# Will this change to a Trainium2 kernel pass its check?

The kernel runs 3 model parts in a row (w2v, aftf, olmo1) on the 8 cores of one Trainium2 chip. It is written with Tile and Bass and kept as a source tree under src/, which a build step joins into one file. The check builds it, runs it in the instruction-level simulator with the race detector on, and compares the outputs with a reference. The source before the change passes.

## The change

~~~diff
--- a/src/w2v/attend.py
+++ b/src/w2v/attend.py
@@ -8,26 +8,26 @@
 from src.w2v.qkv import Heads, Projection
 ENTER = [
     *(("C", 0), ("X", 0), ("N", 0, "p"), ("W", 0), ("C", 1), ("X", 1), ("N", 1, "a"), ("C", 2), ("X", 2), ("T", 0), ("C", 3), ("N", 2, "p"), ("X", 3)),
-    *(("T", 1), ("C", 4), ("B", 0, 2), ("W", 1), ("X", 4), ("Q", 0, 0, 0), ("N", 3, "p"), ("C", 5), ("Q", 0, 0, 1), ("K", 0, 0, 0), ("N", 4, "d")),
-    *(("K", 0, 0, 1), ("C", 6), ("T", 2), ("X", 5, 6), ("T", 3), ("W", 2), ("B", 2, 3), ("C", 7), ("V", 0, 0, 0), ("V", 0, 0, 1), ("T", 4), ("N", 5, "p")),
-    *(("N", 6, "d"), ("C", 8), ("L", 8), ("A",), ("X", 7, 8), ("Q", 0, 1, 0), ("C", 9), ("X", 9), ("Q", 0, 1, 1), ("N", 7, "p"), ("T", 6), ("K", 0, 1, 0)),
-    *(("K", 0, 1, 1), ("N", 9, "d"), ("T", 5), ("N", 8, "p"), ("T", 7)),
+    *(("T", 1), ("C", 4), ("W", 1), ("X", 4), ("T", 2), ("B", 0, 2), ("Q", 0, 0, 0), ("N", 3, "p"), ("C", 5), ("Q", 0, 0, 1), ("K", 0, 0, 0), ("N", 4, "d")),
+    *(("K", 0, 0, 1), ("C", 6), ("X", 5, 6), ("T", 3), ("T", 4), ("W", 2), ("B", 2, 3), ("C", 7), ("V", 0, 0, 0), ("V", 0, 0, 1), ("N", 5, "p"), ("N", 6, "d")),
+    *(("Q", 0, 1, 0), ("Q", 0, 1, 1), ("C", 8), ("L", 8), ("A",), ("X", 7, 8), ("K", 0, 1, 0), ("N", 7, "p"), ("K", 0, 1, 1), ("C", 9), ("X", 9), ("T", 6)),
+    *(("N", 9, "d"), ("T", 5), ("N", 8, "p")),
 ]
+M = ("M",)
 PROJECT = [
-    *(("M",), ("M",), ("V", 0, 1, 0), ("M",), ("M",), ("T", 8), ("M",), ("Q", 1, 0, 0), ("M",), ("M",), ("Q", 1, 0, 1), ("M",), ("M",), ("K", 1, 0, 0)),
-    *(("R", 0, 0), ("M",), ("M",), ("K", 1, 0, 1), ("E", 0, 0, 0), ("M",), ("M",), ("V", 0, 1, 1), ("M",), ("M",), ("T", 9), ("L", 2), ("E", 0, 0, 1)),
-    *(("M",), ("M",), ("V", 1, 0, 0), ("M",), ("M",), ("E", 0, 0, 2), ("Q", 1, 1, 0), ("M",), ("E", 0, 0, 3), ("Q", 1, 1, 1), ("K", 1, 1, 0), ("R", 0, 1)),
-    *(("E", 0, 0, 4), ("K", 1, 1, 1), ("V", 1, 0, 1)),
+    *(M, M, ("T", 7), M, M, ("T", 8), M, M, ("T", 9), ("L", 2), M, M, ("Q", 1, 0, 0), ("R", 0, 0), M, ("Q", 1, 0, 1), M, ("Z", 0, 0), M, ("K", 1, 0, 0), M),
+    *(("E", 0, 0, 0), M, ("K", 1, 0, 1), M, ("E", 0, 0, 1), M, ("V", 0, 1, 0), M, ("E", 0, 0, 2), M, ("V", 0, 1, 1), M, ("E", 0, 0, 3), M, ("Q", 1, 1, 0), M),
+    *(("Q", 1, 1, 1), ("R", 0, 1), ("E", 0, 0, 4), ("K", 1, 1, 0), ("Z", 0, 1), ("K", 1, 1, 1)),
 ]
 MIX_FIRST = [
-    *(("M",), ("M",), ("S", 0, 0), ("E", 0, 1, 0), ("M",), ("M",), ("M",), ("M",), ("S", 0, 1), ("E", 0, 1, 1), ("M",), ("M",), ("M",), ("M",)),
-    *(("V", 1, 1, 0), ("E", 0, 1, 2), ("F", 0, 0), ("M",), ("M",), ("V", 1, 1, 1), ("E", 0, 1, 3), ("F", 0, 1), ("R", 1, 0), ("M",), ("M",)),
-    *(("M",), ("M",), ("E", 0, 1, 4), ("M",), ("M",), ("S", 0, 2), ("E", 1, 0, 0), ("M",), ("M",)),
+    *(("E", 0, 1, 0), ("V", 1, 0, 0), M, M, ("V", 1, 0, 1), ("E", 0, 1, 1), M, M, ("S", 0, 0), M, M, ("E", 0, 1, 2), M, M, ("F", 0, 0), ("S", 0, 1), M, M),
+    *(("E", 0, 1, 3), M, M, ("R", 1, 0), ("V", 1, 1, 0), M, ("F", 0, 1), M, ("E", 0, 1, 4), ("Z", 1, 0), M, M, ("V", 1, 1, 1), M, M, ("S", 0, 2), ("E", 1, 0, 0)),
+    *(M, M),
 ]
 MIX_SECOND = [
-    *(("R", 1, 1), ("F", 0, 2), ("S", 0, 3), ("E", 1, 0, 1), ("F", 0, 3), ("S", 0, 4), ("E", 1, 0, 2), ("E", 1, 0, 3), ("F", 0, 4), ("E", 1, 0, 4)),
-    *(("E", 1, 1, 0), ("E", 1, 1, 1), ("S", 1, 0), ("E", 1, 1, 2), ("S", 1, 1), ("E", 1, 1, 3), ("F", 1, 0), ("S", 1, 2), ("E", 1, 1, 4), ("F", 1, 1)),
-    *(("F", 1, 2), ("S", 1, 3), ("S", 1, 4), ("F", 1, 3), ("F", 1, 4)),
+    *(("E", 1, 0, 1), ("R", 1, 1), ("F", 0, 2), ("S", 0, 3), ("E", 1, 0, 2), ("Z", 1, 1), ("F", 0, 3), ("S", 0, 4), ("E", 1, 0, 3), ("F", 0, 4)),
+    *(("E", 1, 0, 4), ("E", 1, 1, 0), ("E", 1, 1, 1), ("S", 1, 0), ("E", 1, 1, 2), ("S", 1, 1), ("F", 1, 0), ("E", 1, 1, 3), ("S", 1, 2), ("F", 1, 1)),
+    *(("E", 1, 1, 4), ("F", 1, 2), ("S", 1, 3), ("S", 1, 4), ("F", 1, 3), ("F", 1, 4)),
 ]
 def attend(env, more_loads, own):
     tables.switch(env, tables.LOGEXP)
@@ -57,7 +57,8 @@
         "K": lambda *at: proj.queries_or_keys(1, *at),
         "V": proj.values,
         "M": maxima.step,
-        "R": maxima.rows,
+        "R": maxima.turn,
+        "Z": maxima.place,
         "E": mixing.exponentials,
         "S": mixing.sums,
         "F": mixing.turn,
@@ -67,6 +68,7 @@
             steps[kind](*at)
     follow(ENTER)
     follow(PROJECT)
+    proj.last_bank()
     maxima.more_banks()
     follow(MIX_FIRST)
     mixing.more_banks()
--- a/src/w2v/maxima.py
+++ b/src/w2v/maxima.py
@@ -2,27 +2,28 @@
 from src.w2v.config import CHUNKS, E, HALF, HEADS, SEG, SEG_TILES, SEGS
 class Maxima:
     def __init__(self, env, space, heads):
-        self.env, self.heads = env, heads
+        self.env, self.heads, self.turned = env, heads, {}
         self.part = [space.tile([P, SEG_TILES, HEADS, 2], F32, f"max_part{s}") for s in range(SEGS)]
         self.minus = space.tile([P, SEG_TILES, P], BF16, "max_minus")
         self.ps = env.arena.banks((6, 7), [P, HALF], F32, "max_ps")
         env.nc.gpsimd.memset(self.minus[:], 0.0)
         self.units = [(s, i, c, h) for s in range(SEGS) for i in range(SEG_TILES) for c in range(2) for h in range(HEADS)]
     def more_banks(self):
-        self.ps = self.env.arena.banks((2, 3, 6, 7), [P, HALF], F32, "max_ps")
+        self.ps = self.env.arena.banks((6, 7, 2), [P, HALF], F32, "max_ps")
     def step(self):
         nc, (s, i, c, h) = self.env.nc, self.units.pop(0)
         ps, row, col = self.ps(), s * SEG + i * P, s * SEG + c * HALF
         nc.tensor.matmul(ps[:], self.heads.q[:, h, row : row + P], self.heads.k[:, h, col : col + HALF], start=True, stop=True)
         nc.vector.tensor_reduce(self.part[s][:, i, 1 - h, c : c + 1], ps[:], axis=AX.X, op=ALU.max)
-    def rows(self, s, c):
+    def turn(self, s, c):
         nc, (first, last) = self.env.nc, CHUNKS[s][c]
         nc.vector.tensor_reduce(self.minus[:, first:last, ::E], self.part[s][:, first:last], axis=AX.X, op=ALU.max, negate=True)
-        ps = self.env.arena.bank(5, [P, last - first, P], BF16, "max_turn")
+        ps = self.turned[s, c] = self.env.arena.bank(5, [P, last - first, P], BF16, "max_turn")
         for i in range(first, last):
             nc.tensor.transpose(ps[:, i - first, :], self.minus[:, i, :], self.env.consts.identity[:])
-        flat, cols = ps[:].rearrange("p t c -> p (t c)"), slice(s * SEG + first * P, s * SEG + last * P)
-        for h, copy in enumerate((nc.scalar.copy, nc.vector.tensor_copy)):
+    def place(self, s, c):
+        (first, last), flat = CHUNKS[s][c], self.turned.pop((s, c))[:].rearrange("p t c -> p (t c)")
+        for h in range(HEADS):
             o = self.heads.other(h)
-            copy(self.heads.q[o, h, cols], flat[o, :])
+            self.env.nc.vector.tensor_copy(self.heads.q[o, h, s * SEG + first * P : s * SEG + last * P], flat[o, :])
 
--- a/src/w2v/qkv.py
+++ b/src/w2v/qkv.py
@@ -1,7 +1,7 @@
 from src.common.base import ACT, ALU, BANK, BF16, F32, KT, P
 from src.common.stream import fetch, row_runs
 from src.w2v.config import CHUNKS, E, HEADS, SEG_TILES, TILES, TOKENS
-HOW = {(0, 0, 0): "act", (0, 0, 1): "pool", (0, 1, 0): "pool", (0, 1, 1): "pool", (1, 0, 0): "act", (1, 0, 1): "dve", (1, 1, 0): "act", (1, 1, 1): "dve"}
+HOW = {(0, 0, 0): "act", (0, 0, 1): "pool", (0, 1, 0): "pool", (0, 1, 1): "pool", (1, 0, 0): "act", (1, 0, 1): "act", (1, 1, 0): "act", (1, 1, 1): "dve"}
 class Heads:
     def __init__(self, env, space):
         nc = env.nc
@@ -40,6 +40,8 @@
         fetch(env, sems(), self.rows, biases, env.nc.scalar)
     def load(self, j, sem):
         fetch(self.env, sem, self.raw[j], [(self.raw[j][:], row_runs(self.env.ins[f"w2v_w_{'qkv'[j]}"]))])
+    def last_bank(self):
+        self.vps = self.env.arena.banks((3,), [P, BANK // P, P], F32, "v_ps")
     def gained(self, j):
         g = self.gain[:].unsqueeze(2).broadcast_to([P, KT, P])
         self.env.nc.gpsimd.tensor_tensor(self.w[j][:], self.raw[j][:], g, ALU.mult)
@@ -75,11 +77,12 @@
             nc.gpsimd.tensor_copy(dst[own(1), 1, cols], dst[own(1), 0, cols])
             nc.gpsimd.memset(dst[self.heads.extra(0), 0, cols], 0.0)
             return
-        nc.scalar.activation(dst[own(0), 0, cols], ps[own(0), :n], ACT.Identity, bias=bias[own(0), :])
-        if how == "act":
-            nc.scalar.activation(dst[own(1), 1, cols], ps[own(1), :n], ACT.Identity, bias=bias[own(1), :])
-        else:
-            nc.vector.tensor_scalar(dst[own(1), 1, cols], ps[own(1), :n], bias[own(1), :], None, ALU.add)
+        for h in range(HEADS):
+            to, src, b = dst[own(h), h, cols], ps[own(h), :n], bias[own(h), :]
+            if how == "act":
+                nc.scalar.activation(to, src, ACT.Identity, bias=b)
+            else:
+                nc.vector.tensor_scalar(to, src, b, None, ALU.add)
     def values(self, s, c, half):
         nc, heads = self.env.nc, self.heads
         first, last = (s * SEG_TILES + t for t in CHUNKS[s][c])
~~~

## Review

The diff reorders the step lists in src/w2v/attend.py, splits maxima.rows into turn and place, and calls proj.last_bank before maxima.more_banks. From the attend.py hunks: which objects are built, in which order, and when does mixing.more_banks run relative to the changed lists?

~~~text
$ cat -n src/w2v/attend.py | sed -n '1,80p'
1	from src.common import tables
2	from src.common.base import BF16, CORES, P
3	from src.common.warm import warm
4	from src.w2v.config import OWN
5	from src.w2v.entry import Entry
6	from src.w2v.maxima import Maxima
7	from src.w2v.mixing import Mixing
8	from src.w2v.qkv import Heads, Projection
9	ENTER = [
10	    *(("C", 0), ("X", 0), ("N", 0, "p"), ("W", 0), ("C", 1), ("X", 1), ("N", 1, "a"), ("C", 2), ("X", 2), ("T", 0), ("C", 3), ("N", 2, "p"), ("X", 3)),
11	    *(("T", 1), ("C", 4), ("B", 0, 2), ("W", 1), ("X", 4), ("Q", 0, 0, 0), ("N", 3, "p"), ("C", 5), ("Q", 0, 0, 1), ("K", 0, 0, 0), ("N", 4, "d")),
12	    *(("K", 0, 0, 1), ("C", 6), ("T", 2), ("X", 5, 6), ("T", 3), ("W", 2), ("B", 2, 3), ("C", 7), ("V", 0, 0, 0), ("V", 0, 0, 1), ("T", 4), ("N", 5, "p")),
13	    *(("N", 6, "d"), ("C", 8), ("L", 8), ("A",), ("X", 7, 8), ("Q", 0, 1, 0), ("C", 9), ("X", 9), ("Q", 0, 1, 1), ("N", 7, "p"), ("T", 6), ("K", 0, 1, 0)),
14	    *(("K", 0, 1, 1), ("N", 9, "d"), ("T", 5), ("N", 8, "p"), ("T", 7)),
15	]
16	PROJECT = [
17	    *(("M",), ("M",), ("V", 0, 1, 0), ("M",), ("M",), ("T", 8), ("M",), ("Q", 1, 0, 0), ("M",), ("M",), ("Q", 1, 0, 1), ("M",), ("M",), ("K", 1, 0, 0)),
18	    *(("R", 0, 0), ("M",), ("M",), ("K", 1, 0, 1), ("E", 0, 0, 0), ("M",), ("M",), ("V", 0, 1, 1), ("M",), ("M",), ("T", 9), ("L", 2), ("E", 0, 0, 1)),
19	    *(("M",), ("M",), ("V", 1, 0, 0), ("M",), ("M",), ("E", 0, 0, 2), ("Q", 1, 1, 0), ("M",), ("E", 0, 0, 3), ("Q", 1, 1, 1), ("K", 1, 1, 0), ("R", 0, 1)),
20	    *(("E", 0, 0, 4), ("K", 1, 1, 1), ("V", 1, 0, 1)),
21	]
22	MIX_FIRST = [
23	    *(("M",), ("M",), ("S", 0, 0), ("E", 0, 1, 0), ("M",), ("M",), ("M",), ("M",), ("S", 0, 1), ("E", 0, 1, 1), ("M",), ("M",), ("M",), ("M",)),
24	    *(("V", 1, 1, 0), ("E", 0, 1, 2), ("F", 0, 0), ("M",), ("M",), ("V", 1, 1, 1), ("E", 0, 1, 3), ("F", 0, 1), ("R", 1, 0), ("M",), ("M",)),
25	    *(("M",), ("M",), ("E", 0, 1, 4), ("M",), ("M",), ("S", 0, 2), ("E", 1, 0, 0), ("M",), ("M",)),
26	]
27	MIX_SECOND = [
28	    *(("R", 1, 1), ("F", 0, 2), ("S", 0, 3), ("E", 1, 0, 1), ("F", 0, 3), ("S", 0, 4), ("E", 1, 0, 2), ("E", 1, 0, 3), ("F", 0, 4), ("E", 1, 0, 4)),
29	    *(("E", 1, 1, 0), ("E", 1, 1, 1), ("S", 1, 0), ("E", 1, 1, 2), ("S", 1, 1), ("E", 1, 1, 3), ("F", 1, 0), ("S", 1, 2), ("E", 1, 1, 4), ("F", 1, 1)),
30	    *(("F", 1, 2), ("S", 1, 3), ("S", 1, 4), ("F", 1, 3), ("F", 1, 4)),
31	]
32	def attend(env, more_loads, own):
33	    tables.switch(env, tables.LOGEXP)
34	    work, ring = env.arena.space("work"), env.arena.space("ring", skip=env.arena.base_of_slot(8))
35	    entry = Entry(env, ring)
36	    warm(env, 7, 9.0)
37	    heads = Heads(env, work)
38	    proj = Projection(env, ring, entry.h, heads)
39	    sems = [env.stream.lend() for _ in range(14)]
40	    for kind in "xxxqxxkxvxx":
41	        entry.load(sems.pop()) if kind == "x" else proj.load("qkv".index(kind), sems.pop())
42	    proj.load_vectors(sems.pop)
43	    mix = work.tile([P, CORES, OWN], BF16, "mix")
44	    maxima = Maxima(env, work, heads)
45	    mixing = Mixing(env, work, ring, heads, proj.bias[:, 2:3], mix)
46	    norms = dict(d=env.nc.vector, p=env.nc.gpsimd, a=env.nc.scalar)
47	    steps = {
48	        "C": entry.statistics,
49	        "X": entry.columns_of,
50	        "N": lambda t, e: entry.norm(t, norms[e]),
51	        "A": more_loads,
52	        "W": proj.gained,
53	        "B": proj.biases,
54	        "L": lambda n: env.stream.more(n, entry.stats.last),
55	        "T": entry.turn,
56	        "Q": lambda *at: proj.queries_or_keys(0, *at),
57	        "K": lambda *at: proj.queries_or_keys(1, *at),
58	        "V": proj.values,
59	        "M": maxima.step,
60	        "R": maxima.rows,
61	        "E": mixing.exponentials,
62	        "S": mixing.sums,
63	        "F": mixing.turn,
64	    }
65	    def follow(names):
66	        for kind, *at in names:
67	            steps[kind](*at)
68	    follow(ENTER)
69	    follow(PROJECT)
70	    maxima.more_banks()
71	    follow(MIX_FIRST)
72	    mixing.more_banks()
73	    follow(MIX_SECOND)
74	    env.links.scatter([(own[:], mix[:])], "R p S a -> S p R a")
~~~

The look showed that in attend.py the PROJECT list runs before maxima.more_banks (line 70) and mixing.more_banks comes at line 72, between MIX_FIRST and MIX_SECOND; the new last_bank goes before line 70. From the name Mixing on line 45: which banks do mixing.exponentials, sums and turn use, and which tiles do they read?

~~~text
$ cat -n src/w2v/mixing.py | sed -n '1,70p'
1	from src.common.base import ACT, ALU, BANK, BF16, CORES, F32, P
2	from src.w2v.config import CHUNKS, E, HEADS, SCALE, SEG, SEG_TILES, SEGS, TAIL
3	class Mixing:
4	    def __init__(self, env, space, wide_space, heads, bias, mix):
5	        self.env, self.heads, self.bias, self.mix = env, heads, bias, mix
6	        (first, second), (third, last) = CHUNKS
7	        assert first[1] - first[0] == last[1] - last[0]
8	        width = lambda chunk: [P, SEG_TILES, HEADS, (chunk[1] - chunk[0]) * P]
9	        turn = space.turns(1, width(first), BF16, "exp_narrow")
10	        wide = [wide_space.tile(width(chunk), BF16, f"exp_wide{s}") for s, chunk in enumerate((second, third))]
11	        self.ex = [[turn(), wide[0]], [wide[1], turn()]]
12	        self.rec = space.turns(2, [P, HEADS], F32, "mix_rec")
13	        self.rows = space.turns(2, [P, HEADS, E], BF16, "mix_rows")
14	        self.ps = env.arena.banks((0,), [P, HEADS, BANK], F32, "exp_ps")
15	        self.sum = env.arena.banks((4,), [P, HEADS, E + 1], F32, "mix_ps")
16	        self.turn_ps = env.arena.banks((5,), [P, P], BF16, "mix_turn")
17	        self.open = {}
18	    def exponentials(self, s, c, j):
19	        nc, heads, ps = self.env.nc, self.heads, self.ps()
20	        a, b = (s * SEG + t * P for t in CHUNKS[s][c])
21	        key = s * SEG + j * P
22	        for h in range(HEADS):
23	            nc.tensor.matmul(ps[:, h, : b - a], heads.k[:, h, key : key + P], heads.q[:, h, a:b], start=True, stop=True)
24	        nc.scalar.activation(self.ex[s][c][:, j], ps[:, :, : b - a], ACT.Exp, scale=SCALE)
25	    def more_banks(self):
26	        self.ps = self.env.arena.banks((2, 0), [P, HEADS, BANK], F32, "exp_ps")
27	        self.sum = self.env.arena.banks((4, 6), [P, HEADS, E + 1], F32, "mix_ps")
28	        self.turn_ps = self.env.arena.banks((5, 7), [P, P], BF16, "mix_turn")
29	    def sums(self, s, i):
30	        nc = self.env.nc
31	        c = next(c for c, (a, b) in enumerate(CHUNKS[s]) if a <= i < b)
32	        at, ps = (i - CHUNKS[s][c][0]) * P, self.sum()
33	        for h in range(HEADS):
34	            for j in range(SEG_TILES):
35	                v = self.heads.v[:, s * SEG_TILES + j, h, :]
36	                nc.tensor.matmul(ps[:, h, :], self.ex[s][c][:, j, h, at : at + P], v, start=j == 0, stop=j == SEG_TILES - 1)
37	        rec, rows = self.rec(), self.rows()
38	        self.open[s, i] = rows
39	        nc.vector.reciprocal(rec[:], ps[:, :, E])
40	        nc.vector.tensor_tensor(rows[:], ps[:, :, 0:E], rec[:].unsqueeze(2).broadcast_to([P, HEADS, E]), ALU.mult)
41	    def turn(self, s, i):
42	        nc, rows, tp = self.env.nc, self.open.pop((s, i)), self.turn_ps()
43	        nc.tensor.transpose(tp[:], rows[:].rearrange("p h e -> p (h e)"), self.env.consts.identity[:])
44	        t = s * SEG_TILES + i
45	        if t < CORES:
46	            dst = self.mix[:, t, TAIL:].rearrange("p (two t) -> p two t", two=2)
47	            src = tp[:].rearrange("p (t two) -> p two t", two=2)
48	        else:
49	            first = (t - CORES) * (P // TAIL)
50	            dst = self.mix[:, first : first + P // TAIL, 0:TAIL]
51	            src = tp[:].rearrange("p (o t) -> p o t", t=TAIL)
52	        nc.scalar.activation(dst, src, ACT.Identity, bias=self.bias)
~~~

The look at attend.py showed Projection built on line 38 from entry.h and heads, ahead of Maxima and Mixing. From the diff hunks in src/w2v/qkv.py: which banks do the queries, keys and values use, and which engine copies fill heads.q and heads.k?

~~~text
$ cat -n src/w2v/qkv.py | sed -n '1,80p'
1	from src.common.base import ACT, ALU, BANK, BF16, F32, KT, P
2	from src.common.stream import fetch, row_runs
3	from src.w2v.config import CHUNKS, E, HEADS, SEG_TILES, TILES, TOKENS
4	HOW = {(0, 0, 0): "act", (0, 0, 1): "pool", (0, 1, 0): "pool", (0, 1, 1): "pool", (1, 0, 0): "act", (1, 0, 1): "dve", (1, 1, 0): "act", (1, 1, 1): "dve"}
5	class Heads:
6	    def __init__(self, env, space):
7	        nc = env.nc
8	        self.q = space.tile([P, HEADS, TOKENS], BF16, "q_heads")
9	        self.k = space.tile([P, HEADS, TOKENS], BF16, "k_heads")
10	        self.v = space.tile([P, TILES, HEADS, E + 1], BF16, "v_heads")
11	        for h in range(HEADS):
12	            nc.vector.memset(self.q[self.other(h), h, :], 0.0)
13	            nc.vector.memset(self.k[self.other(h), h, :], 0.0)
14	            nc.gpsimd.memset(self.k[self.extra(h), h, :], 1.0)
15	        nc.vector.memset(self.v[:, :, :, E : E + 1], 1.0)
16	    @staticmethod
17	    def own(h):
18	        return slice(E * h, E * h + E)
19	    @staticmethod
20	    def other(h):
21	        return slice(E * (1 - h), E * (1 - h) + E)
22	    @staticmethod
23	    def extra(h):
24	        return slice(E * (1 - h), E * (1 - h) + 1)
25	class Projection:
26	    def __init__(self, env, space, h, heads):
27	        self.env, self.h, self.heads, self.open = env, h, heads, {}
28	        self.raw, self.w = ([space.tile([P, KT, P], BF16, f"qkv_{n}{j}") for j in range(3)] for n in ("raw", "gained"))
29	        self.bias = env.hold.tile([P, 3], F32, "qkv_bias")
30	        self.ps = env.arena.banks((2, 3), [P, BANK], F32, "qk_ps")
31	        self.vps = env.arena.banks((4,), [P, BANK // P, P], F32, "v_ps")
32	    def load_vectors(self, sems):
33	        env = self.env
34	        self.gain, self.shift = (env.hold.tile([P, KT], BF16, f"norm_{n}") for n in "gb")
35	        self.rows = env.hold.tile([3, P], BF16, "qkv_bias_rows")
36	        order = "(p k) -> p k"
37	        for tile, name in ((self.gain, "w2v_g_a"), (self.shift, "w2v_b_a")):
38	            fetch(env, sems(), tile, [(tile[:], env.ins[name][:].rearrange(order, p=P))], env.nc.scalar)
39	        biases = [(self.rows[j : j + 1, :], env.ins[f"w2v_b_{n}"][:].unsqueeze(0)) for j, n in enumerate("qkv")]
40	        fetch(env, sems(), self.rows, biases, env.nc.scalar)
41	    def load(self, j, sem):
42	        fetch(self.env, sem, self.raw[j], [(self.raw[j][:], row_runs(self.env.ins[f"w2v_w_{'qkv'[j]}"]))])
43	    def gained(self, j):
44	        g = self.gain[:].unsqueeze(2).broadcast_to([P, KT, P])
45	        self.env.nc.gpsimd.tensor_tensor(self.w[j][:], self.raw[j][:], g, ALU.mult)
46	    def biases(self, first, last):
47	        env, nc, shift = self.env, self.env.nc, self.shift
48	        if first == 0:
49	            self.own = env.hold.tile([P, 3], F32, "qkv_own_bias")
50	            turned = env.arena.bank(5, [P, 4], BF16, "bias_turn")
51	            nc.tensor.transpose(turned[:, 0:3], self.rows[:], env.consts.identity[0:3, 0:3])
52	            nc.vector.tensor_copy(self.own[:], turned[:, 0:3])
53	        ps = env.arena.bank(6, [P, 3], F32, "bias_ps")
54	        for j in range(first, last):
55	            for k in range(KT):
56	                nc.tensor.matmul(ps[:, j : j + 1], self.raw[j][:, k, :], shift[:, k : k + 1], start=k == 0, stop=k == KT - 1)
57	        nc.vector.tensor_tensor(self.bias[:, first:last], ps[:, first:last], self.own[:, first:last], ALU.add)
58	    def _half(self, key, half, new):
59	        if half == 0:
60	            self.open[key] = new()
61	        return self.open[key], range(half * KT // 2, (half + 1) * KT // 2)
62	    def queries_or_keys(self, j, s, c, half):
63	        nc, heads = self.env.nc, self.heads
64	        ps, ks = self._half((j, s, c), half, self.ps)
65	        first, last = (s * SEG_TILES + t for t in CHUNKS[s][c])
66	        at, n, dst = first * P, (last - first) * P, (heads.q, heads.k)[j]
67	        for k in ks:
68	            nc.tensor.matmul(ps[:, :n], self.w[j][:, k, :], self.h[:, k, at : at + n], start=k == 0, stop=k == KT - 1)
69	        if half:
70	            self._spread(dst, ps, slice(at, at + n), n, self.bias[:, j : j + 1], HOW[j, s, c])
71	    def _spread(self, dst, ps, cols, n, bias, how):
72	        nc, own = self.env.nc, self.heads.own
73	        if how == "pool":
74	            nc.scalar.activation(dst[:, 0, cols], ps[:, :n], ACT.Identity, bias=bias)
75	            nc.gpsimd.tensor_copy(dst[own(1), 1, cols], dst[own(1), 0, cols])
76	            nc.gpsimd.memset(dst[self.heads.extra(0), 0, cols], 0.0)
77	            return
78	        nc.scalar.activation(dst[own(0), 0, cols], ps[own(0), :n], ACT.Identity, bias=bias[own(0), :])
79	        if how == "act":
80	            nc.scalar.activation(dst[own(1), 1, cols], ps[own(1), :n], ACT.Identity, bias=bias[own(1), :])
~~~

The two looks showed mixing.turn drawing bank 5 (mixing.py line 16, then 5 and 7 at line 28) and bias_turn on bank 5 at qkv.py line 50. In the diff, F(0,1) lies between R(1,0) and Z(1,0), and F(0,2) between R(1,1) and Z(1,1), while max_turn is on bank 5. From env.arena.bank in the diff: where are bank and banks defined, and who else in src/ draws banks?

~~~text
$ grep -rnE 'def banks?\b|arena\.banks?\(|class Arena' src
src/olmo1/finish.py:12:    ps = env.arena.bank(4 + t, [P, OUT], F32, "share_ps")
src/olmo1/glu.py:9:        self.sides = [[env.arena.bank(2 * side + i, [P, TOKENS], F32, f"glu_ps{side}{i}") for i in range(2)] for side in range(2)]
src/olmo1/glu.py:64:        return [self.env.arena.bank(4 * (1 - t) + c, [P, BANK], F32, "down_ps") for c in range(WIDTH // BANK)]
src/common/norm.py:39:        self.stat = lambda what: env.arena.bank(bank, [P, self.n], F32, f"{name}_{what}")
src/common/norm.py:72:    ps = env.arena.bank(bank, [P, tiles], F32, f"{name}_ps")
src/common/warm.py:5:    ps = env.arena.bank(bank, [P, BANK], F32, "warm_ps")
src/common/arena.py:11:class Arena:
src/common/arena.py:27:    def bank(self, number, shape, dtype, name):
src/common/arena.py:30:    def banks(self, numbers, shape, dtype, name):
src/common/mlp.py:21:        self.ups = [env.arena.bank(b, [P, n], F32, f"{name}_up{b}") for b in banks]
src/common/project.py:6:        self.held = [env.arena.bank(b, [P, self.per, n], F32, f"{name}{i}") for i, b in enumerate(numbers)]
src/common/rows.py:4:    ps = env.arena.bank(bank, [tokens, KT, P], BF16, f"{name}_ps")
src/common/rows.py:12:    ps = env.arena.bank(bank, [P, KT, tokens], BF16, f"{name}_ps")
src/common/columns.py:21:        ps = env.arena.bank(bank, [P, total], BF16, f"turn_{group}")
src/aftf/near.py:22:            ps = self.env.arena.bank(3 + r % 2, [P, TILES, P], BF16, "near_turn")
src/aftf/mlp.py:11:        self.ups = [env.arena.bank(i, [P, TOKENS], F32, f"aftf_up_ps{i}") for i in range(HID_TILES)]
src/aftf/mlp.py:33:        banks = [env.arena.bank(b, [P, TOKENS], F32, f"aftf_down_ps{b}") for b in (4, 5, 6)]
src/aftf/mlp.py:54:        nc, ps, first = self.env.nc, self.env.arena.bank(4, [P, 2, KT // 2 * OWN], F32, "aftf_sum_ps"), None
src/aftf/features.py:19:        ps = self.env.arena.bank(bank, [P, TOKENS], F32, f"aftf_proj{j}")
src/aftf/features.py:41:        ps = self.env.arena.bank(bank, [P, TILES, P], BF16, f"{name}_turn")
src/aftf/features.py:52:        acc = self.env.arena.bank(bank, [P, TOKENS], F32, f"{name}_ps")
src/w2v/mixing.py:14:        self.ps = env.arena.banks((0,), [P, HEADS, BANK], F32, "exp_ps")
src/w2v/mixing.py:15:        self.sum = env.arena.banks((4,), [P, HEADS, E + 1], F32, "mix_ps")
src/w2v/mixing.py:16:        self.turn_ps = env.arena.banks((5,), [P, P], BF16, "mix_turn")
src/w2v/mixing.py:26:        self.ps = self.env.arena.banks((2, 0), [P, HEADS, BANK], F32, "exp_ps")
src/w2v/mixing.py:27:        self.sum = self.env.arena.banks((4, 6), [P, HEADS, E + 1], F32, "mix_ps")
src/w2v/mixing.py:28:        self.turn_ps = self.env.arena.banks((5, 7), [P, P], BF16, "mix_turn")
src/w2v/maxima.py:8:        self.ps = env.arena.banks((6, 7), [P, HALF], F32, "max_ps")
src/w2v/maxima.py:12:        self.ps = self.env.arena.banks((2, 3, 6, 7), [P, HALF], F32, "max_ps")
src/w2v/maxima.py:21:        ps = self.env.arena.bank(5, [P, last - first, P], BF16, "max_turn")
src/w2v/qkv.py:30:        self.ps = env.arena.banks((2, 3), [P, BANK], F32, "qk_ps")
src/w2v/qkv.py:31:        self.vps = env.arena.banks((4,), [P, BANK // P, P], F32, "v_ps")
src/w2v/qkv.py:50:            turned = env.arena.bank(5, [P, 4], BF16, "bias_turn")
src/w2v/qkv.py:53:        ps = env.arena.bank(6, [P, 3], F32, "bias_ps")
src/w2v/entry.py:16:        self.turned = env.arena.banks((0, 1), [P, KT, P], BF16, "turned")
~~~

The listing put bank and banks in src/common/arena.py lines 27 and 30, and in src/w2v it showed bank users in mixing.py, maxima.py, qkv.py and entry.py. From those two lines: does drawing a bank give each call its own tile with placed memory, and does it free an older tile of that bank?

~~~text
$ cat -n src/common/arena.py | sed -n '1,60p'
1	from math import prod
2	from concourse import mybir
3	from src.common.base import KIB
4	SLOT_BYTES = 8 * KIB
5	SLOTS = 17
6	ZONES = dict(hold=11 * KIB, lands=24 * KIB + 512, work=36 * KIB, ring=SLOTS * SLOT_BYTES)
7	SIDE = 12 * KIB
8	LIMIT = 207 * KIB + 768
9	ALIGN = 32
10	BANK_BYTES = 2 * KIB
11	class Arena:
12	    def __init__(self, stack, tc):
13	        assert sum(ZONES.values()) <= LIMIT, sum(ZONES.values())
14	        self.sbuf = stack.enter_context(tc.sbuf_pool(name="arena", bufs=1))
15	        self.psum = stack.enter_context(tc.psum_pool(name="banks", bufs=1))
16	        self.base, at = {}, 0
17	        for name, size in ZONES.items():
18	            self.base[name] = at
19	            at += size
20	    @staticmethod
21	    def base_of_slot(n):
22	        return n * SLOT_BYTES
23	    def space(self, zone, skip=0, size=None):
24	        end = self.base[zone] + (ZONES[zone] if size is None else skip + size)
25	        assert end <= self.base[zone] + ZONES[zone]
26	        return Space(self, zone, self.base[zone] + skip, end)
27	    def bank(self, number, shape, dtype, name):
28	        assert number * BANK_BYTES + prod(shape[1:]) * mybir.dt.size(dtype) <= 8 * BANK_BYTES
29	        return self.psum.tile(shape, dtype, name=name, offset=number * BANK_BYTES)
30	    def banks(self, numbers, shape, dtype, name):
31	        return Turns(lambda i: self.bank(numbers[i % len(numbers)], shape, dtype, name))
32	class Turns:
33	    def __init__(self, make):
34	        self.make, self.count = make, 0
35	    def __call__(self):
36	        self.count += 1
37	        return self.make(self.count - 1)
38	class Space:
39	    def __init__(self, arena, zone, at, end):
40	        self.arena, self.zone, self.at, self.end = arena, zone, at, end
41	    def _take(self, shape, dtype):
42	        at, size = self.at, prod(shape[1:]) * mybir.dt.size(dtype)
43	        self.at += -(-size // ALIGN) * ALIGN
44	        assert self.at <= self.end, f"{self.zone}: {self.at - self.end} bytes too many"
45	        return at
46	    def tile(self, shape, dtype, name):
47	        return self.arena.sbuf.tile(shape, dtype, name=name, offset=self._take(shape, dtype))
48	    def turns(self, n, shape, dtype, name):
49	        places = [self._take(shape, dtype) for _ in range(n)]
50	        return Turns(lambda i: self.arena.sbuf.tile(shape, dtype, name=name, offset=places[i % n]))
51	    def sub(self, size):
52	        at = self.at
53	        self.at += -(-size // ALIGN) * ALIGN
54	        assert self.at <= self.end
55	        return Space(self.arena, self.zone, at, self.at)
56	    def over(self):
57	        return Space(self.arena, self.zone, self.at, self.end)
~~~

The look showed that arena.py line 29 places each bank tile at a fixed offset of number times 2 KiB, in a pool that is made once, with no free in those lines; whether an older tile on the bank is kept is not shown there. From that psum.tile call with offset: where in the libraries is a tile at a given offset placed, and what is done with overlapping older tiles?

~~~text
$ grep -rnE 'offset.*(overlap|evict|release|live)|(overlap|evict|released?|stale).*(tile|offset)|def tile\(|TileRelease|tile_release' lib/concourse
(library or docs, not printed)
~~~

The grep pointed to lib/concourse/tile_rust.pyi line 111 and line 220 as the tile methods, and to release handling in tile_autobufs.py; placement itself was not shown. From the tile method at line 111, as used by arena.py line 29: what does its stub say of a given offset, of overlap with a tile still to be read, and of the waits?

~~~text
$ cat -n lib/concourse/tile_rust.pyi | sed -n '96,175p'
(library or docs, not printed)
~~~

The stub lines showed that tile takes an optional offset, and said nothing about overlap or waits. Arena.bank at arena.py line 29 passes that offset, so the rule for reuse of bank 5 is still open: which pages in docs say what happens when a tile at an offset covers an older tile that is read later?

~~~text
$ grep -rnE 'offset=|overlap|still (be )?(read|used)|deadlock|releas' docs
(library or docs, not printed)
~~~

The grep pointed to docs/trainium-docs/programming-models/02-tile.md line 29 and line 48, where placed tiles are said to be able to overlap, with Tile adding the waits. From those lines: what does a tile's first write wait for when an older tile on its bytes has a reader later in program order?

~~~text
$ cat -n docs/trainium-docs/programming-models/02-tile.md | sed -n '26,85p'
(library or docs, not printed)
~~~

The page answered that a tile's first write waits for the last use of tiles written earlier on its bytes, so F(0,1) on bank 5 must wait for Z(1,0). Whether the queued steps between them may be reordered is open. From the tc passed to Arena at arena.py line 12: does src/ set the scheduling order?

~~~text
$ grep -rnE 'manual_schedule|TileContext|Arena\(|priority|schedul|reorder' src
src/main.py:1:from src import schedule
src/main.py:6:    schedule.run(tc, ins, outs)
src/schedule.py:17:    env.arena = Arena(stack, tc)
src/schedule.py:19:    stack.enter_context(tc.manual_schedule(engines={ENG.PE, ENG.SP, ENG.Activation, ENG.DVE}))
~~~

The grep answered that src/schedule.py line 19 enters tc.manual_schedule for PE, SP, Activation and DVE. That decides whether the transpose of F(0,1) on PE can be passed by later PE work. From that call: what do the pages say manual_schedule does to the order of instructions on a listed engine, and what on a wait cycle?

~~~text
$ grep -rnE manual_schedule docs/trainium-docs/programming-models
(library or docs, not printed)
~~~

The grep pointed to 02-tile.md line 184, which answered that inside such a region an engine named in engines= keeps the order written in the kernel, while Tile still adds the waits that the data needs; the result of a cycle was not shown. Another hazard stays open: turn in the diff takes maxima of CHUNKS rows, and the new lists move R among the M steps. From CHUNKS in the diff: how many tiles has each chunk?

~~~text
$ cat -n src/w2v/config.py | sed -n '1,30p'
1	from src.common.base import P
2	TOKENS = 1280
3	TILES = TOKENS // P
4	SEG = 640
5	SEGS = TOKENS // SEG
6	SEG_TILES = SEG // P
7	E = 64
8	HEADS = 2
9	SCALE = 0.125
10	EPS = 1e-5
11	CHUNKS = (((0, 2), (2, 5)), ((0, 3), (3, 5)))
12	HALF = SEG // 2
13	TAIL, EVEN, ODD = 32, 64, 64
14	OWN = TAIL + EVEN + ODD
15	REST = slice(0, TAIL + EVEN)
16	NEXT = slice(TAIL + EVEN, OWN)
17	HEAD_ROWS = 1024
18	FULL = 2
19	VECTORS = ["w2v_b_o", "w2v_g_m", "w2v_b_m", "w2v_b_up", "w2v_b_down"]
~~~

The config look answered that segment 0 has chunks of 2 and 3 tiles and segment 1 of 3 and 2 (line 11). With 2 heads and 2 column halves, a tile takes 4 M steps; R(1,0) needs 3 x 4 = 12, and 12 M steps precede it in the new MIX_FIRST. Whether the check reports the bank 5 cycle as a deadlock is still open.

## Verdict

1. The change splits rows into turn (R) and place (Z), so a max_turn tile on PSUM bank 5 stays live from R to Z. Before, R ended with its copies and no F could come between.
2. mixing.turn also draws bank 5 (mixing.py line 16; bank 5 first again after line 28). New MIX_FIRST has R(1,0), V, M, F(0,1), M, E(0,1,4), Z(1,0). MIX_SECOND has R(1,1), F(0,2), S(0,3), E, Z(1,1).
3. arena.py line 29 places both at the same offset. Tile makes the first write of mix_turn, the transpose at mixing.py line 43, wait for the last use of max_turn: the vector copies in Z(1,0).
4. schedule.py line 19 holds PE and DVE to written order. The M after F(0,1) has its PE matmul behind that transpose, and its DVE tensor_reduce ahead of Z(1,0). Transpose waits for Z, Z for the reduce, the reduce for the matmul, the matmul for the transpose: a cycle. F(0,2) forms another through S(0,3), whose reciprocal (mixing.py line 39) precedes Z(1,1).
5. Maxima counts close: R(1,0) needs 3 x 4 = 12 M steps and has 12 (config.py line 11).
6. Banks 2 and 3: v_ps on 3, max_ps on 2 and exp_ps at mixing.py line 26 follow older tiles, with Tile's waits. The end of values was not read, so its copies stay open, with less weight.
7. The bank 5 cycle weighs most: deadlock.

Forecast: deadlock.

## The check

~~~text
tile_stack_w2v_aftf_olmo1.py: 44 modules, 1525 lines
E   concourse.bass_interp.DeadlockException: Deadlock detected!
E   Tile slot_1274 (needed by I-5709, InstRemoteWaitInc from src/common/stream.py:16) is waiting for a slot of tag 'offset=155136 bytes=8192 bufs=1 align_bytes=32' of pool 'arena' (bufs=1); live tiles on the bytes of that tag's free slots: h_all_129.
E   Tile mix_turn_933 (needed by I-934, InstMatmult from src/w2v/mixing.py:43) is waiting for a slot of tag 'offset=10240 bytes=2048 bufs=1 align_bytes=32' of pool 'banks' (bufs=1); all of that tag's slots are held by max_turn_917.
E   If the tiles on a line above must be live at the same time, raise bufs= for their tag or give some of them another tag.
E   If tiles on the same bytes must be live at the same time, give one of them other bytes, for example with offset= or a larger ring window.
Core 0 deadlocked waiting for tile slot slot_1274 (space=SB, bytes=1048576, tag=Some("offset=155136 bytes=8192 bufs=1 align_bytes=32_arena_95")) in I-5709
Core 0 deadlocked waiting for tile slot mix_turn_933 (space=PSUM, bytes=262144, tag=Some("offset=10240 bytes=2048 bufs=1 align_bytes=32_banks_98")) in I-934
(cores stuck: [0]; every core's waits and its program are in check.log)
1 failed
~~~

## Finding the cause

The result answered the open question: the build reported a deadlock, with mix_turn_933 at mixing.py line 43 waiting for the bank 5 slot held by max_turn_917, and slot_1274 waiting for h_all_129. From qkv.py, where the earlier look ended at line 80: what reads h and v_ps in values, and on which engine, so that holding h_all can be explained?

~~~text
$ cat -n src/w2v/qkv.py | sed -n '58,112p'
58	                nc.tensor.matmul(ps[:, j : j + 1], self.raw[j][:, k, :], shift[:, k : k + 1], start=k == 0, stop=k == KT - 1)
59	        nc.vector.tensor_tensor(self.bias[:, first:last], ps[:, first:last], self.own[:, first:last], ALU.add)
60	    def _half(self, key, half, new):
61	        if half == 0:
62	            self.open[key] = new()
63	        return self.open[key], range(half * KT // 2, (half + 1) * KT // 2)
64	    def queries_or_keys(self, j, s, c, half):
65	        nc, heads = self.env.nc, self.heads
66	        ps, ks = self._half((j, s, c), half, self.ps)
67	        first, last = (s * SEG_TILES + t for t in CHUNKS[s][c])
68	        at, n, dst = first * P, (last - first) * P, (heads.q, heads.k)[j]
69	        for k in ks:
70	            nc.tensor.matmul(ps[:, :n], self.w[j][:, k, :], self.h[:, k, at : at + n], start=k == 0, stop=k == KT - 1)
71	        if half:
72	            self._spread(dst, ps, slice(at, at + n), n, self.bias[:, j : j + 1], HOW[j, s, c])
73	    def _spread(self, dst, ps, cols, n, bias, how):
74	        nc, own = self.env.nc, self.heads.own
75	        if how == "pool":
76	            nc.scalar.activation(dst[:, 0, cols], ps[:, :n], ACT.Identity, bias=bias)
77	            nc.gpsimd.tensor_copy(dst[own(1), 1, cols], dst[own(1), 0, cols])
78	            nc.gpsimd.memset(dst[self.heads.extra(0), 0, cols], 0.0)
79	            return
80	        for h in range(HEADS):
81	            to, src, b = dst[own(h), h, cols], ps[own(h), :n], bias[own(h), :]
82	            if how == "act":
83	                nc.scalar.activation(to, src, ACT.Identity, bias=b)
84	            else:
85	                nc.vector.tensor_scalar(to, src, b, None, ALU.add)
86	    def values(self, s, c, half):
87	        nc, heads = self.env.nc, self.heads
88	        first, last = (s * SEG_TILES + t for t in CHUNKS[s][c])
89	        if half == 0:
90	            self.open["v", s, c] = self.vps()
91	        ps, middle = self.open["v", s, c], (first + last) // 2
92	        for t in range(*((first, middle) if half == 0 else (middle, last))):
93	            for k in range(KT):
94	                nc.tensor.matmul(ps[:, t - first, :], self.h[:, k, t * P : (t + 1) * P], self.w[2][:, k, :], start=k == 0, stop=k == KT - 1)
95	        if half:
96	            src = ps[:, : last - first, :].rearrange("p t (h e) -> p t h e", h=HEADS)
97	            nc.scalar.copy(heads.v[:, first:last, :, 0:E], src)
~~~

The look answered that values and queries_or_keys read self.h in PE matmuls (qkv.py lines 70 and 94), and scalar.copy reads v_ps at line 97; V(1,1,1) stands behind F(0,1) in the changed MIX_FIRST. From stream.py:16 in the message: how does stream hand out ring slots, and does its wait on h_all stem from the same cycle?

~~~text
$ grep -rnE . src/common/stream.py
1:from src.common.arena import SLOTS
2:from src.common.base import P
3:from src.common.order import wait_for
4:SLOT = 4096
5:class Block:
6:    def __init__(self, stream, srcs):
7:        self.stream, self.srcs, self.views, self.slot, self.over = stream, srcs, None, None, False
8:        assert all(s.shape[0] == P for s in srcs) and sum(s.shape[1] * s.shape[2] for s in srcs) <= SLOT
9:    @property
10:    def view(self):
11:        (one,) = self.views
12:        return one
13:    def done(self):
14:        self.stream.release(self)
15:def fetch(env, sem, tile, transfers, queue=None, behind=None):
16:    with env.tc.tile_critical(name="fetch", done={(sem, 16 * len(transfers)): [tile]}):
17:        wait_for(env, env.tc.active_crit_inst, behind)
18:        for dst, src in transfers:
19:            (queue or env.nc.sync).dma_start(dst, src).then_inc(sem, 16)
20:class Stream:
21:    def __init__(self, env, slots):
22:        self.env, self.slots, self.blocks, self.loaded, self.freed = env, slots, [], 0, 0
23:        self.sems = [env.tc.alloc_semaphore(f"slot{i}") for i in range(SLOTS)]
24:        self.gate, self.paused, self.lent = None, True, 0
25:    def lend(self):
26:        self.lent += 1
27:        return self.sems[SLOTS - self.lent]
28:    def plan(self, loads):
29:        new = [Block(self, src if isinstance(src, list) else [src]) for src in loads]
30:        self.blocks += new
31:        return new
32:    def fill(self, upto):
33:        while self.loaded < min(upto, len(self.blocks)):
34:            block = self.blocks[self.loaded]
35:            slot, at, block.views = self.slots(), 0, []
36:            block.slot = slot
37:            for src in block.srcs:
38:                _, k, n = src.shape
39:                block.views.append(slot[:, at : at + k * n].rearrange("p (k n) -> p k n", k=k))
40:                at += k * n
(61 lines in all)
~~~

The look answered in part: stream.py line 35 takes a ring slot in fill, and lines 41 to 61 were not shown. The slot's wait for h_all is likely a consequence, since V(1,1,1), a PE reader of h (qkv.py line 94), stands behind the blocked F(0,1). Does the build pass once no F lies between R and Z of a chunk?

The message names mix_turn_933, needed by the matmul at mixing.py line 43, waiting for the bank 5 slot (offset 10240 = 5 x 2048) held by max_turn_917. The changed MIX_FIRST places F(0,1) between R(1,0) and Z(1,0), and MIX_SECOND places F(0,2) between R(1,1) and Z(1,1). The change split rows so that max_turn lives from R to Z. PE and DVE keep written order (schedule.py line 19): the transpose of F(0,1) waits for the copies of Z(1,0), these stand behind the tensor_reduce of the M after F(0,1), and its matmul stands behind the transpose. F(0,2) would close a second cycle through S(0,3). The slot_1274 wait for h_all is likely a consequence, since V(1,1,1) reads h behind F(0,1).

~~~diff
--- a/src/w2v/attend.py
+++ b/src/w2v/attend.py
@@ -21,11 +21,11 @@
 ]
 MIX_FIRST = [
     *(("E", 0, 1, 0), ("V", 1, 0, 0), M, M, ("V", 1, 0, 1), ("E", 0, 1, 1), M, M, ("S", 0, 0), M, M, ("E", 0, 1, 2), M, M, ("F", 0, 0), ("S", 0, 1), M, M),
-    *(("E", 0, 1, 3), M, M, ("R", 1, 0), ("V", 1, 1, 0), M, ("F", 0, 1), M, ("E", 0, 1, 4), ("Z", 1, 0), M, M, ("V", 1, 1, 1), M, M, ("S", 0, 2), ("E", 1, 0, 0)),
+    *(("E", 0, 1, 3), M, ("F", 0, 1), M, ("R", 1, 0), ("V", 1, 1, 0), M, M, ("E", 0, 1, 4), ("Z", 1, 0), M, M, ("V", 1, 1, 1), M, M, ("S", 0, 2), ("E", 1, 0, 0)),
     *(M, M),
 ]
 MIX_SECOND = [
-    *(("E", 1, 0, 1), ("R", 1, 1), ("F", 0, 2), ("S", 0, 3), ("E", 1, 0, 2), ("Z", 1, 1), ("F", 0, 3), ("S", 0, 4), ("E", 1, 0, 3), ("F", 0, 4)),
+    *(("F", 0, 2), ("E", 1, 0, 1), ("R", 1, 1), ("S", 0, 3), ("E", 1, 0, 2), ("Z", 1, 1), ("F", 0, 3), ("S", 0, 4), ("E", 1, 0, 3), ("F", 0, 4)),
     *(("E", 1, 0, 4), ("E", 1, 1, 0), ("E", 1, 1, 1), ("S", 1, 0), ("E", 1, 1, 2), ("S", 1, 1), ("F", 1, 0), ("E", 1, 1, 3), ("S", 1, 2), ("F", 1, 1)),
     *(("E", 1, 1, 4), ("F", 1, 2), ("S", 1, 3), ("S", 1, 4), ("F", 1, 3), ("F", 1, 4)),
 ]
~~~

The build likely finds no cycle: each max_turn on bank 5 is read by its Z before the next F draws that bank. R(1,0) still follows 12 M steps, so the maxima stay complete, and the 8 cores likely match the reference. The check likely passes.

~~~text
tile_stack_w2v_aftf_olmo1.py: 44 modules, 1525 lines
Relative error of output 0 in the simulator: 3.455e-03
Relative error of output 1 in the simulator: 4.429e-03
Relative error of output 2 in the simulator: 5.473e-03
1 passed
~~~

The fix was run again with one part left out at a time (lines of the changed kernel):
- src/w2v/attend.py:24: needed; without it: E   concourse.bass_interp.DeadlockException: Deadlock detected!
- src/w2v/attend.py:28: needed; without it: E   concourse.bass_interp.DeadlockException: Deadlock detected!

## Why

The change splits rows in src/w2v/maxima.py into turn (R) and place (Z), so max_turn on bank 5 stays in use from R to Z. Its lists put F(0,1) between R(1,0) and Z(1,0), and F(0,2) between R(1,1) and Z(1,1); both draw mix_turn on bank 5. The build deadlocked: mix_turn_933 waited for the slot held by max_turn_917. Moving both F steps ahead of their R passed, and leaving out either move brought back a deadlock. The M after F(0,1) has its matmul behind that transpose on PE and its tensor_reduce ahead of Z(1,0) on DVE; the runs do not isolate this path, nor the wait of slot_1274 for h_all_129.

In these runs the build deadlocked with an F on bank 5 between max_turn's draw and its copies, and the kernels without one passed.

Read before the verdict: src/w2v/attend.py:1-80, src/w2v/mixing.py:1-70, src/w2v/qkv.py:1-80, src/common/arena.py:1-60, lib/concourse/tile_rust.pyi:96-175, docs/trainium-docs/programming-models/02-tile.md:26-85, src/w2v/config.py:1-30.
